# Will this change to a Trainium2 kernel pass its check?

The kernel runs 3 model parts in a row (amd135, samvit, qwen05) on the 8 cores of one Trainium2 chip. It is written with Tile and Bass and kept as a source tree under src/, which a build step joins into one file. The check builds it, runs it in the instruction-level simulator with the race detector on, and compares the outputs with a reference. The source before the change passes.

## The change

~~~diff
--- a/src/common/out.py
+++ b/src/common/out.py
@@ -1,5 +1,6 @@
 from src.common.kinds import ALU
 from src.common.pe import flips, wide
+from src.common.stream import row
 def turn(k, r, part):
     t, s = k.t, k.s
     k.pe.wait_ge(s.mi, 3 * r + 2 + part)
@@ -13,14 +14,16 @@
     first, count = ((0, 4), (4, 2))[part]
     dst = t.mixT[:, first : first + count].rearrange("p c n -> p (c n)")
     k.dve.tensor_copy(dst, t.bank16(2)[:, 0 : 128 * count]).then_inc(s.tm, 1)
-def product(k, r, part, weight, bias=None):
+def product(k, r, part, place, bias=None):
     t, s = k.t, k.s
+    n, _ = place(0)
+    k.pe.wait_ge(s.ld[n % 10], 32 * (n // 10 + 1))
     k.pe.wait_ge(s.tm, 4 * r + 2 * part + 2)
     first, count = ((0, 4), (4, 2))[part]
     for c in range(first, first + count):
         if c == 0 and bias is not None:
             wide(k.pe, t.pair(0), *bias, True, False)
-        last = wide(k.pe, t.pair(0), t.mixT[:, c], weight(c), c == 0 and bias is None, c == 5)
+        last = wide(k.pe, t.pair(0), t.mixT[:, c], row(k, *place(c), 768), c == 0 and bias is None, c == 5)
     if part:
         last.then_inc(s.o, 1)
 def residual(k, r, ready=0):
--- a/src/schedule.py
+++ b/src/schedule.py
@@ -48,17 +48,17 @@
     consts.load_later(k)
     gather.fetch(k, 1)
     stream.fill_all(k, LOADS + 4, second[4:], used[LOADS + 4 :])
+    k.sp.wait_ge(s.pvd, 24)
+    cache.load(k)
     k.sp.wait_ge(s.hx, 16)
     n, loads = sam_config.FIRST_LOAD, list(sam_plan.loads(k))
-    stream.fill_all(k, n, loads[0:4], used[n:])
-    k.sp.wait_ge(s.pvd, 24)
-    cache.load(k)
+    stream.fill_all(k, n, loads[0:2], used[n:])
 def feed_more(k):
     s = k.s
     used = [None] * RING + plan.used(s, 0) + plan.used(s, 1) + sam_plan.used(s)
     n, loads = sam_config.FIRST_LOAD, list(sam_plan.loads(k))
     k.sp.wait_ge(s.xa, 16)
-    stream.fill_all(k, n + 4, loads[4:6], used[n + 4 :])
+    stream.fill_all(k, n + 2, loads[2:6], used[n + 2 :])
     k.sp.wait_ge(s.lpv, 16)
     stream.fill_all(k, n + 6, loads[6:], used[n + 6 :])
     n, loads = q_config.FIRST_LOAD, list(q_plan.loads(k))
@@ -86,7 +86,7 @@
             if r == 0:
                 consts.spread_bias(k)
             attend.emit(k, r)
-            weight = lambda c, r=r: stream.row(k, *plan.narrow(r, plan.WO + c), 768)
+            weight = lambda c, r=r: plan.narrow(r, plan.WO + c)
             out.product(k, r, 0, weight)
             out.turn(k, r, 1)
             out.turned(k, r, 1)
@@ -119,7 +119,7 @@
         swap.send_input(k)
         cache.turn(k)
         sam_attend.emit(k)
-        weight = lambda i: stream.row(k, *sam_plan.narrow(sam_plan.WO + i), 768)
+        weight = lambda i: sam_plan.narrow(sam_plan.WO + i)
         out.product(k, sam_config.ROUND, 0, weight, (sam_qkv.bias(k, sam_config.B_O), k.t.brow))
         out.turn(k, sam_config.ROUND, 1)
         out.turned(k, sam_config.ROUND, 1)
~~~

## Review

The diff changes src/schedule.py and src/common/out.py. What order of loads and waits does src/schedule.py hold before the change?

~~~text
$ cat -n src/schedule.py | sed -n '1,80p'
1	from concourse import mybir
2	from src.amd135 import attend, finish, gather, mlp, plan, qkv
3	from src.amd135.config import EPS, LAYERS, LOADS
4	from src.common import consts, halves, norm, out, pe, stream
5	from src.common.arena import RING
6	from src.common.kinds import BF, CORES, P
7	from src.qwen05 import begin, cache
8	from src.qwen05 import config as q_config
9	from src.qwen05 import finish as q_finish
10	from src.qwen05 import mix as q_mix
11	from src.qwen05 import mlp as q_mlp
12	from src.qwen05 import norm as q_norm
13	from src.qwen05 import out as q_out
14	from src.qwen05 import plan as q_plan
15	from src.qwen05 import qkv as q_qkv
16	from src.qwen05 import scores as q_scores
17	from src.samvit import attend as sam_attend
18	from src.samvit import config as sam_config
19	from src.samvit import finish as sam_finish
20	from src.samvit import mlp as sam_mlp
21	from src.samvit import plan as sam_plan
22	from src.samvit import qkv as sam_qkv
23	from src.samvit import swap
24	AMD135 = """knock ring kg vg kt eye mask maskw vecs cs csr x xb hT ra rb kr qr kT vA qT mE mL mT pT rs4 mix mixT sg hid hidT stat
25	xs brow hank turn mnew tabT vrow gains hank32 cs2 tq tabB kn hB rB pr po"""
26	SAMVIT = "knock ring eye vecs brow hank x xb hT kT vA qT mE mT pT rs4 mix mixT hid hidT stat lnst xs kp vp kn kpos xq hB pr po"
27	QWEN05 = """ring eye vecs turn ones ones32 mnew stat kpos xq pgh pgx yq qx qa qs qm qh qk qc qg qn vt ma mb mc nm d28 qw qwn rq qo mx
28	ph px pt pgt sq hq yp yb yo"""
29	def first_meeting(k):
30	    t, nc = k.t, k.nc
31	    nc.gpsimd.memset(t.knock[:], 0.0)
32	    with k.tc.collective(replica_groups=[list(range(CORES))], shared_outs=[t.knocks[:]], sems=1) as cc:
33	        inc = cc.remote_dma_broadcast_einops(t.knocks[:], t.knock[:], remote_sem=cc.sems[0], repeat="R p f -> S p R f")
34	        cc.wait_inc(cc.sems[0], inc, acquire=[t.knocks[:]], block_collective=True)
35	def feed(k):
36	    s = k.s
37	    used = [None] * RING + plan.used(s, 0) + plan.used(s, 1)
38	    first, second = (list(plan.loads(k, r)) for r in range(LAYERS))
39	    stream.fill_all(k, 0, first[0:1], used)
40	    consts.load_turns(k)
41	    stream.fill_all(k, 1, first[1:4], used[1:])
42	    consts.load_masks(k)
43	    gather.fetch(k, 0)
44	    consts.load_bias(k)
45	    stream.fill_all(k, 4, first[4:], used[4:])
46	    k.sp.wait_ge(s.hx, 8)
47	    stream.fill_all(k, LOADS, second[0:4], used[LOADS:])
48	    consts.load_later(k)
49	    gather.fetch(k, 1)
50	    stream.fill_all(k, LOADS + 4, second[4:], used[LOADS + 4 :])
51	    k.sp.wait_ge(s.hx, 16)
52	    n, loads = sam_config.FIRST_LOAD, list(sam_plan.loads(k))
53	    stream.fill_all(k, n, loads[0:4], used[n:])
54	    k.sp.wait_ge(s.pvd, 24)
55	    cache.load(k)
56	def feed_more(k):
57	    s = k.s
58	    used = [None] * RING + plan.used(s, 0) + plan.used(s, 1) + sam_plan.used(s)
59	    n, loads = sam_config.FIRST_LOAD, list(sam_plan.loads(k))
60	    k.sp.wait_ge(s.xa, 16)
61	    stream.fill_all(k, n + 4, loads[4:6], used[n + 4 :])
62	    k.sp.wait_ge(s.lpv, 16)
63	    stream.fill_all(k, n + 6, loads[6:], used[n + 6 :])
64	    n, loads = q_config.FIRST_LOAD, list(q_plan.loads(k))
65	    stream.fill_all(k, n, loads[0:3], used[n:])
66	    k.sp.wait_ge(s.hx, 24)
67	    stream.fill_all(k, n + 3, loads[3:], used[n + 3 :])
68	def amd135(k):
69	    s = k.s
70	    shared = [d[:, :, :] for d in (*k.keys_all[0].values(), *k.keys_all[1].values(), *k.values_all[0], *k.values_all[1])]
71	    tensors = k.used(AMD135) + shared
72	    with k.tc.tile_critical(done=k.ended(tensors, (s.ep, s.ea, s.ev, s.eg, s.es))):
73	        feed(k)
74	        for r in range(LAYERS):
75	            if r == 0:
76	                pe.warm(k, 5, 18)
77	            norm.rms(k, 2 * r, consts.gain(k, 6 * r), EPS)
78	            if r == 0:
79	                consts.build_turns(k)
80	            qkv.products(k, r)
~~~

src/schedule.py lines 35 to 67 show the sp order of loads and waits. Hazards: rows of WO in a load other than that of place(0), ring slots refilled, sp waits in a new order (deadlock), cache.load after fewer loads, counts of ld. In which loads does the samvit plan put WO?

~~~text
$ cat -n src/samvit/plan.py | sed -n '1,60p'
1	from src.common.stream import blocks, chunks, rows
2	from src.samvit.config import FIRST_LOAD
3	WK, WV, WQ, WO = 0, 6, 12, 18
4	def narrow(c):
5	    return FIRST_LOAD + c // 6, 768 * (c % 6)
6	def up(c, j):
7	    return FIRST_LOAD + 4 + c // 4, 1536 * (c % 4) + 768 * j
8	def down(c):
9	    return (FIRST_LOAD + 5, 3072 + 768 * c) if c < 4 else (FIRST_LOAD + 6, 768 * (c - 4))
10	def loads(k):
11	    w = {n: rows(k.ins["samvit_w_" + n][:, :], 6) for n in ("q", "k", "v", "up")}
12	    wo, wd = chunks(k.ins["samvit_w_o"][:, :]), blocks(k.ins["samvit_w_down"][:, :], 768)
13	    for m in (w["k"], w["v"], w["q"], wo):
14	        yield (0, m[:, 0:3]), (3 * 768, m[:, 3:6])
15	    yield (0, w["up"][:, 0:2]), (2 * 1536, w["up"][:, 2:4])
16	    yield (0, w["up"][:, 4:6]), (2 * 1536, wd[0][:, 0:4])
17	    yield (0, wd[0][:, 4:6]), (2 * 768, wd[1])
18	def used(s):
19	    return [(s.qkv, 7), (s.qkv, 8), (s.qkv, 9), (s.o, 3), (s.gu, 20), (s.dn, 6), (s.dn, 6)]
~~~

The diff shows that the amd135 lambda calls plan.narrow(r, plan.WO + c), for two layers. The wait added in product names the load of place(0) alone. In which loads of the ring does the amd135 plan put the six rows of WO?

~~~text
$ cat -n src/amd135/plan.py | sed -n '1,70p'
1	from src.amd135.config import LOADS
2	from src.common.stream import blocks, chunks, rows
3	WK, WQ, WV, WO = 0, 6, 12, 18
4	def narrow(r, c):
5	    return LOADS * r + c // 6, 768 * (c % 6)
6	def gate(r, c):
7	    return LOADS * r + 4, 1024 * c
8	def up(r, c):
9	    return LOADS * r + 5, 1024 * c
10	def down(r, c):
11	    return LOADS * r + 6, 768 * c
12	def loads(k, r):
13	    w = {n: rows(k.ins["amd135_w_" + n][r], 6) for n in ("q", "k", "v", "gate", "up")}
14	    wo, wd = chunks(k.ins["amd135_w_o"][r]), blocks(k.ins["amd135_w_down"][r], 512)
15	    for m in (w["k"], w["q"], w["v"], wo):
16	        yield (0, m[:, 0:3]), (3 * 768, m[:, 3:6])
17	    for name in ("gate", "up"):
18	        yield (0, w[name][:, 0:3]), (3 * 1024, w[name][:, 3:6])
19	    yield (0, wd[0]), (4 * 768, wd[1])
20	def used(s, r):
21	    return [(s.qkv, 3 * r + i) for i in (1, 2, 3)] + [(s.o, r + 1), (s.gu, 8 * r + 8), (s.gu, 8 * r + 8), (s.dn, 2 * r + 2)]
~~~

The plans answer that c // 6 is 3 for all six rows of WO in both plans, so one load holds them: place(0) covers all. The schedule lines call stream.fill_all with a load number, a list of loads and a list of used waits, without their meaning. Which queue issues a load, and which semaphore and slot does it use?

~~~text
$ cat -n src/common/stream.py | sed -n '1,60p'
1	from src.common.arena import RING
2	def fill_all(k, first, loads, used):
3	    for i, pieces in enumerate(loads):
4	        fill(k, first + i, pieces, used[i])
5	def fill(k, n, pieces, used):
6	    assert len(pieces) == 2
7	    if used is not None:
8	        k.sp.wait_ge(*used)
9	    for at, src in pieces:
10	        rows, width = src.shape[1], src.shape[2]
11	        dst = k.t.ring[: src.shape[0], n % RING, at : at + rows * width].rearrange("p (r w) -> p r w", r=rows)
12	        k.sp.dma_start(dst, src).then_inc(k.s.ld[n % RING], 16)
13	def rows(matrix, count):
14	    return matrix.rearrange("(p c) w -> p c w", c=count)
15	def blocks(matrix, n):
16	    return matrix.rearrange("(j p c) w -> j p c w", p=128, c=n // 128)
17	def chunks(matrix):
18	    return matrix.rearrange("(c p) w -> p c w", p=128)
19	def row(k, n, at, width):
20	    return k.t.ring[:, n % RING, at : at + width]
~~~

The schedule lines show cache.load, from src/qwen05/cache.py, and the diff moves it ahead of the wait on hx 16 and the samvit loads. What memory and semaphores does cache.load use?

~~~text
$ cat -n src/qwen05/cache.py | sed -n '1,70p'
1	def load(k):
2	    t, s = k.t, k.s
3	    past = k.ins["qwen05_k_past"][:, :, :, :].rearrange("b k (p j) e -> p (b k) (j e)", p=128)
4	    for half in range(2):
5	        k.sp.dma_start(t.kn[:, 2 * half : 2 * half + 2], past[:, 2 * half : 2 * half + 2]).then_inc(s.kn, 16)
6	def turn(k):
7	    t, s = k.t, k.s
8	    k.pe.wait_ge(s.kn, 32)
9	    for bk in range(4):
10	        if bk >= 2:
11	            k.pe.wait_ge((s.cka, s.ckv)[bk % 2], 1)
12	        bank = t.bank16(6 + bk % 2)
13	        for j in range(8):
14	            last = k.pe.transpose(bank[:, 128 * j : 128 * j + 128], t.kn[:, bk, 128 * j : 128 * j + 128], t.eye[:, 0])
15	        last.then_inc(s.ck, 1)
16	    k.pe.wait_ge(s.cka, 2)
17	    k.pe.wait_ge(s.ckv, 2)
18	    for bk in range(4):
19	        out = t.kpos[:, bk].rearrange("p j n -> p (j n)")
20	        eng, sem = ((k.act, s.cka), (k.dve, s.ckv))[bk % 2]
21	        eng.wait_ge(s.ck, bk + 1)
22	        (eng.copy if bk % 2 == 0 else eng.tensor_copy)(out, t.bank16(6 + bk % 2)[:, :]).then_inc(sem, 1)
~~~

The schedule lines show sp waits on hx, pvd, xa and lpv, without their incrementers. Which lines in src/ increment or wait on these four?

~~~text
$ grep -rnE 's\.(hx|pvd|xa|lpv|kc|vc)\b' src
src/samvit/mlp.py:24:        pe.wait_ge(s.hx, 24)
src/samvit/swap.py:8:    sends.to_pair(k, t.vp, t.vA[:].rearrange("p h e -> p (h e)"), s.pv, s.lpv)
src/samvit/swap.py:11:    k.pool.wait_ge(s.xa, 16)
src/samvit/finish.py:4:    k.dve.wait_ge(s.xa, 16)
src/samvit/attend.py:66:    last.then_inc(s.pvd, 1)
src/schedule.py:46:    k.sp.wait_ge(s.hx, 8)
src/schedule.py:51:    k.sp.wait_ge(s.hx, 16)
src/schedule.py:54:    k.sp.wait_ge(s.pvd, 24)
src/schedule.py:60:    k.sp.wait_ge(s.xa, 16)
src/schedule.py:62:    k.sp.wait_ge(s.lpv, 16)
src/schedule.py:66:    k.sp.wait_ge(s.hx, 24)
src/schedule.py:114:        norm.layer(k, sam_config.NORM, 0, (s.xa, 16), k.t.xs, sam_config.G_A, sam_config.B_A, sam_config.EPS)
src/schedule.py:135:        for sem, n in ((s.lpk, 16), (s.lpv, 16), (s.ly0, 4), (s.ly1, 4), (s.lhx, 56), (s.lpx, 48)):
src/common/halves.py:6:    jobs = [(flat(t.hB), flat(t.hT), s.hx, 8)]
src/common/softmax.py:31:        k.act.wait_ge(s.pvd, m - KEPT + 1)
src/common/softmax.py:41:    k.dve.wait_ge(s.pvd, done)
src/amd135/mlp.py:22:        pe.wait_ge(s.hx, 8 * r + 8)
src/amd135/columns.py:49:    last.then_inc(s.pvd, 1)
src/amd135/finish.py:7:    exchange.scatter_rows(k, t.xs[:], t.xb[:], s.xa, s.lxa)
src/amd135/gather.py:25:        sp.wait_ge(s.pvd, 12 * r)
src/amd135/gather.py:45:    k.pool.wait_ge(s.pvd, 12 * r + 12)
~~~

In the old order kn is written after hx 16 and pvd 24, in the new order after pvd 24. The schedule lines list kn among the AMD135 tiles, whose memory src/common/arena.py is likely to set. Which offsets does that file give to kn and its neighbours?

~~~text
$ cat -n src/common/arena.py | sed -n '1,80p'
1	from concourse import mybir
2	from src.common.kinds import BF, F32, P
3	BYTES = {BF: 2, F32: 4}
4	RING, SLOT = 10, 6144
5	ROWS = [
6	    ("ring", [RING, SLOT], BF, None),
7	    ("kg", [3, 8, 256], BF, None),
8	    ("vg", [8, 780], BF, None),
9	    ("kt", [6, 1024], BF, None),
10	    ("eye", [3, P], BF, None),
11	    ("mask", [8, 64], BF, None),
12	    ("maskw", [2, P], BF, None),
13	    ("vecs", [96], F32, None),
14	    ("brow", [768], BF, None),
15	    ("cs", [4, 32], F32, None),
16	    ("csr", [4, 32], F32, None),
17	    ("hank", [2, 6, 256], BF, None),
18	    ("turn", [5, P], BF, None),
19	    ("ones", [P], BF, None),
20	    ("ones32", [P], F32, None),
21	    ("mnew", [14], BF, None),
22	    ("tabT", [640], F32, None),
23	    ("vrow", [P], BF, None),
24	    ("gains", [76], BF, None),
25	    ("x", [768], F32, None),
26	    ("xb", [768], BF, None),
27	    ("hT", [6, P], BF, None),
28	    ("ra", [768], BF, None),
29	    ("rb", [768], BF, None),
30	    ("kr", [768], BF, None),
31	    ("qr", [768], BF, None),
32	    ("kT", [6, P], BF, None),
33	    ("vA", [12, 65], BF, None),
34	    ("qT", [6, P], BF, None),
35	    ("mE", [3, 66], BF, None),
36	    ("mL", [6], BF, None),
37	    ("mT", [3, P], BF, None),
38	    ("pT", [4, 2, 512], BF, None),
39	    ("rs4", [3, 4], F32, None),
40	    ("mix", [768], BF, None),
41	    ("mixT", [6, P], BF, None),
42	    ("sg", [2, 512], BF, "@pT"),
43	    ("hid", [2, 768], BF, "@pT+4096"),
44	    ("hidT", [24, P], BF, None),
45	    ("stat", [16], F32, None),
46	    ("lnst", [16], F32, None),
47	    ("hank32", [6, 352], BF, "@hidT"),
48	    ("hB", [6, P], BF, "@kr"),
49	    ("rB", [1], F32, None),
50	    ("pr", [768], F32, "@mix"),
51	    ("po", [768], F32, "@ra"),
52	    ("xs", [768], BF, "@qr"),
53	    ("kp", [2, 768], BF, "@kt"),
54	    ("vp", [2, 780], BF, "@kt+3072"),
55	    ("kn", [4, 1024], BF, "@kg"),
56	    ("kpos", [4, 8, P], BF, "@vg"),
57	    ("xq", [768], BF, "@kg+8192"),
58	    ("pgh", [8, 14], BF, "@pT+6208"),
59	    ("pgx", [8, 14], F32, "@vg+8192"),
60	    ("pgt", [8, P], BF, "@kg+9984"),
61	    ("yq", [8, 112], F32, "@kt"),
62	    ("qx", [7, 2], F32, "@pT"),
63	    ("qa", [7, 2], F32, "@pT+64"),
64	    ("qs", [7, 2], F32, "@pT+128"),
65	    ("qm", [8], F32, "@pT+192"),
66	    ("qh", [7, 2], BF, "@pT+256"),
67	    ("qk", [9, 2], BF, "@pT+320"),
68	    ("qc", [30], F32, "@pT+384"),
69	    ("qg", [14, 2], BF, "@pT+512"),
70	    ("qn", [2], BF, "@pT+576"),
71	    ("vt", [P], BF, "@pT+640"),
72	    ("ma", [28], F32, "@pT+896"),
73	    ("mb", [28], F32, "@pT+1024"),
74	    ("mc", [28], BF, "@pT+1152"),
75	    ("nm", [1], F32, "@pT+1216"),
76	    ("d28", [28], BF, "@pT+1280"),
77	    ("qw", [2, 224], BF, "@pT+1344"),
78	    ("qwn", [2, 14], BF, "@pT+2240"),
79	    ("rq", [28], F32, "@pT+2304"),
80	    ("qo", [7, 2], BF, "@pT+2432"),
~~~

The arena lines show kn at offset 0 of kg, 4 times 1024 elements of 2 bytes, so kg lies under it. The pvd list shows columns as the incrementer in amd135, with an sp wait at line 25 of src/amd135/gather.py. What does gather put on the sp queue, and at what pvd counts?

~~~text
$ cat -n src/amd135/gather.py | sed -n '1,60p'
1	from src.amd135.config import LAYERS, PAIRS, WINDOWS
2	from src.amd135.qkv import PIECES
3	from src.common import exchange
4	from src.common.kinds import BF, P
5	def buffers(k):
6	    shared = lambda name, shape: k.nc.dram_tensor(name, shape, BF, addr_space="Shared")
7	    k.keys_all = [{g: shared(f"keys{r}{g}", [P, 8, 256]) for g in range(1, PIECES)} for r in range(LAYERS)]
8	    k.values_all = [[shared(f"values{r}{w}", [P, 2, 780]) for w in range(WINDOWS)] for r in range(LAYERS)]
9	def keys_and_values(k, r):
10	    t, s = k.t, k.s
11	    if r:
12	        exchange.wait_credits(k, s.crd, r)
13	    for g in range(PIECES):
14	        k.pool.wait_ge(s.kt, 3 * r + g + 1)
15	        piece = t.kT[:, 2 * g : 2 * g + 2].rearrange("p c n -> p (c n)")
16	        exchange.gather(k, k.keys_all[r][g][:, :, :] if g else t.kg[:, 0], piece, s.ka[r][g], s.lk)
17	    k.pool.wait_ge(s.va, r + 1)
18	    for w in range(WINDOWS):
19	        rows = t.vA[32 * w : 32 * w + 32].rearrange("p h e -> p (h e)")
20	        exchange.gather_rows(k, k.values_all[r][w][:, :, :], rows, s.vr[r][w], s.lv)
21	    in_order(k, r)
22	def fetch(k, r):
23	    t, s, sp = k.t, k.s, k.sp
24	    if r:
25	        sp.wait_ge(s.pvd, 12 * r)
26	        sp.wait_ge(s.kl, 6 * r)
27	    for g in range(1, PIECES):
28	        sp.wait_ge(s.ka[r][g], exchange.SHARED)
29	        sp.dma_start(t.kg[:, g], k.keys_all[r][g][:, :, :]).then_inc(s.kf[r][g], 16)
30	    for w in range(WINDOWS):
31	        sp.wait_ge(s.vr[r][w], exchange.SHARED)
32	        sp.dma_start(t.vg[:, 2 * w : 2 * w + 2], k.values_all[r][w][:, :, :]).then_inc(s.vf[r][w], 16)
33	def in_order(k, r):
34	    t, s = k.t, k.s
35	    src = t.kg[:].rearrange("p g r (h b i) -> p g h b r i", h=2, b=8)
36	    for hp in range(PAIRS):
37	        if hp % 2 == 0:
38	            k.pool.wait_ge(arrived(s, r, hp // 2), 16)
39	        out = t.kt[:, hp].rearrange("p (b r i) -> p b r i", b=8, r=8)
40	        k.pool.tensor_copy(out, src[:, hp // 2, hp % 2]).then_inc(s.kl, 1)
41	def arrived(s, r, g):
42	    return s.kf[r][g] if g else s.ka[r][0]
43	def release(k, r):
44	    s = k.s
45	    k.pool.wait_ge(s.pvd, 12 * r + 12)
46	    exchange.give_credits(k, s.crd, s.crl)
~~~

The diff defers samvit loads, and the schedule lines import src/samvit/qkv.py. Which loads does that file wait on, and is WO among them?

~~~text
$ cat -n src/samvit/qkv.py | sed -n '1,75p'
1	from src.common.kinds import ACT, ALU, P
2	from src.common.pe import wide
3	from src.common.stream import row
4	from src.samvit.config import B_K, B_Q8, B_V, NORM
5	from src.samvit.plan import WK, WQ, WV, narrow
6	def arrive(k, c):
7	    n, _ = narrow(c)
8	    k.pe.wait_ge(k.s.ld[n % 10], 32 * (n // 10 + 1))
9	def products(k):
10	    t, s, pe = k.t, k.s, k.pe
11	    pe.wait_ge(s.lb, 64)
12	    pe.wait_ge(s.ht, 2 * NORM + 2)
13	    arrive(k, WK)
14	    turned(k, 0, WK).then_inc(s.qkv, 1)
15	    wide(pe, t.pair(1), bias(k, B_V), t.brow, True, False)
16	    for c in range(6):
17	        if c == 0:
18	            arrive(k, WV)
19	        last = wide(pe, t.pair(1), t.hT[:, c], row(k, *narrow(WV + c), 768), False, c == 5)
20	    last.then_inc(s.qkv, 1)
21	    arrive(k, WQ)
22	    turned(k, 2, WQ).then_inc(s.qkv, 1)
23	def bias(k, r):
24	    return k.t.eye[:, 0, r : r + 1].broadcast_to([P, P])
25	def turned(k, pair, first):
26	    t = k.t
27	    for hp in range(6):
28	        out = t.pair(pair)[:, 128 * hp : 128 * hp + 128]
29	        for c in range(6):
30	            n, at = narrow(first + c)
31	            last = k.pe.matmul(out, row(k, n, at + 128 * hp, 128), t.hT[:, c], start=c == 0, stop=c == 5)
32	    return last
33	def leave(k):
34	    t, s = k.t, k.s
35	    over = lambda col: t.vecs[:, col : col + 6].unsqueeze(2).broadcast_to([P, 6, P])
36	    rows = lambda pair: t.pair(pair)[:, 0:768].rearrange("p (c n) -> p c n", c=6)
37	    k.dve.wait_ge(s.qkv, 7)
38	    k.dve.tensor_tensor(t.kT[:], rows(0), over(B_K), ALU.add).then_inc(s.kt, 1)
39	    k.act.wait_ge(s.qkv, 8)
40	    k.act.copy(t.vA[:, :, 0:64], t.pair(1)[:, 0:768].rearrange("p (h e) -> p h e", e=64)).then_inc(s.va, 1)
41	    k.dve.wait_ge(s.qkv, 9)
42	    k.dve.scalar_tensor_tensor(t.qT[:], rows(2), 0.125, over(B_Q8), ALU.mult, ALU.add).then_inc(s.qt, 1)
~~~

The pvd grep shows line 49 of src/amd135/columns.py as the amd135 incrementer. After which reads of the keys does that run?

~~~text
$ cat -n src/amd135/columns.py | sed -n '1,60p'
1	from src.amd135.config import UNITS, first_unit
2	from src.common import softmax
3	from src.common.pe import add
4	HALVES = (slice(0, 64), slice(64, 128))
5	FIRST = (0, 0, 64, 96)
6	def scores(k, r, g, w):
7	    t, s, pe = k.t, k.s, k.pe
8	    m, n = 12 * r + 4 * g + w, 128 - 32 * w
9	    if w == 0:
10	        pe.wait_ge(s.kl, 6 * r + 2 * g + 2)
11	        pe.wait_ge(s.mxf, UNITS * r + first_unit("T", g) + 1)
12	    pair = softmax.open_columns(k, m)
13	    for hd in range(2):
14	        hp, base = 2 * g + hd, 2 * n * hd
15	        for u in range(2):
16	            for a, h in enumerate(HALVES):
17	                out = pair[:, 512 * a + base + u * n :][:, 0:n]
18	                kb = 2 * w + u
19	                add(pe, out, t.kt[h, hp, 128 * kb : 128 * kb + 128], t.qT[h, hp, 32 * w :], start=hd == 0 and u == 0)
20	        for a in range(2):
21	            out = pair[:, 512 * a + base :][:, 0 : 2 * n]
22	            softmax.add_maxima(k, out, a, hd, t.mT[:, g, 32 * w :], n, 2)
23	    for u in range(2):
24	        for a, h in enumerate(HALVES):
25	            out = pair[:, 512 * a :][:, 0 : 4 * n].rearrange("p (h u n) -> p h u n", h=2, u=2)[:, :, u, 0:32]
26	            one = t.eye[h, 1, 0:32].unsqueeze(1).broadcast_to([64, 2, 32])
27	            last = add(pe, out, t.maskw[h, u], one, stop=u == 1)
28	    last.then_inc(s.st, 1)
29	def values(k, r, g, w):
30	    t, s, pe = k.t, k.s, k.pe
31	    m, lo = 12 * r + 4 * g + w, FIRST[w]
32	    n = 128 - lo
33	    pe.wait_ge(s.ex, m + 1)
34	    if g == 0:
35	        pe.wait_ge(s.vf[r][w], 16)
36	    if w == 0:
37	        pe.wait_ge(s.va, r + 1)
38	        if 3 * r + g:
39	            pe.wait_ge(s.mi, 3 * r + g)
40	    for hd in range(2):
41	        for a in range(2):
42	            hl = 2 * hd + a
43	            v0 = 65 * (4 * g + hl)
44	            for u in range(2):
45	                at = (2 * hd + u) * n
46	                out = t.bank(3)[lo:128, 65 * hl : 65 * hl + 65]
47	                first, end = w == 0 and hl == 0 and u == 0, w == 3 and hl == 3 and u == 1
48	                last = add(pe, out, t.pT[:, m % 4, a, at : at + n], t.vg[:, 2 * w + u, v0 : v0 + 65], start=first, stop=end)
49	    last.then_inc(s.pvd, 1)
~~~

The samvit qkv file does not wait for WO's load: of the ring's loads it waits only on those of WK, WV and WQ. The pool copies at src/amd135/gather.py lines 35 to 40 read kg. Do the readings of kg stand before the last values on PE?

~~~text
$ cat -n src/amd135/attend.py | sed -n '1,70p'
1	from src.amd135 import columns, gather, scores
2	from src.amd135.config import GROUPS, ORDER, WINDOWS
3	from src.common import out, pe, softmax
4	from src.common.kinds import ACT
5	BEHIND = {(0, 0): [7], (0, 1): [8], (0, 2): [9], (0, 3): [10, 11], (1, 0): [12], (1, 1): [13], (1, 2): [14]}
6	def unit(k, r, i):
7	    kind, j = ORDER[i]
8	    if kind == "E" and j % 2 == 0:
9	        k.pe.wait_ge(gather.arrived(k.s, r, j // 2), 16)
10	    {"E": scores.early, "L": scores.late, "T": scores.flip}[kind](k, r, j)
11	def emit(k, r):
12	    s = k.s
13	    k.pe.wait_ge(s.qt, r + 1)
14	    k.pe.wait_ge(s.va, r + 1)
15	    pe.warm(k, 3, 21)
16	    for i in range(7):
17	        unit(k, r, i)
18	        if i in (1, 3, 4, 6):
19	            pe.warm(k, 3, 2)
20	    late = []
21	    for g in range(GROUPS):
22	        for w in range(WINDOWS):
23	            columns.scores(k, r, g, w)
24	            for i in BEHIND.get((g, w), ()):
25	                unit(k, r, i)
26	            for job in late:
27	                columns.values(k, r, *job)
28	            late = [(g, w)]
29	        if g == 2:
30	            out.turn(k, r, 0)
31	    columns.values(k, r, *late[0])
32	    for i, (kind, j) in enumerate(ORDER):
33	        scores.maxima(k, r, kind, j)
34	        if i == 11:
35	            softmax.mixed(k, 3 * r, 0, 12 * r + 4)
36	    softmax.mixed(k, 3 * r + 1, 1, 12 * r + 8)
37	    out.turned(k, r, 0)
38	    softmax.mixed(k, 3 * r + 2, 2, 12 * r + 12)
39	    for g in range(GROUPS):
40	        for w in range(WINDOWS):
41	            softmax.weights(k, 12 * r + 4 * g + w, 128 - 32 * w, 32 if w == 1 else 0)
42	    k.act.preload_act_table(ACT.Silu)
~~~

src/amd135/attend.py issues early and late from src/amd135/scores.py. Do they read kg, and on which engine?

~~~text
$ cat -n src/amd135/scores.py | sed -n '1,50p'
1	from src.amd135.config import UNITS, first_unit
2	from src.common import softmax
3	from src.common.kinds import ALU
4	from src.common.pe import add
5	HALVES = (slice(0, 64), slice(64, 128))
6	def keys_of(t, hp, first):
7	    at = 128 * (hp % 2) + first
8	    return t.kg[:, hp // 2, :, at : at + 64]
9	def early(k, r, hp):
10	    t, s = k.t, k.s
11	    n = UNITS * r + first_unit("E", hp)
12	    banks = [softmax.open_unit(k, n + a) for a in range(2)]
13	    keys = keys_of(t, hp, 0)
14	    for a, h in enumerate(HALVES):
15	        add(k.pe, banks[a], t.qT[h, hp], keys[h], start=True)
16	    for a, h in enumerate(HALVES):
17	        add(k.pe, banks[a], t.eye[h, 1], t.mask[h], stop=True).then_inc(s.mx, 1)
18	def late(k, r, hp):
19	    t, s = k.t, k.s
20	    n = UNITS * r + first_unit("L", hp)
21	    bank = softmax.open_unit(k, n)
22	    keys = keys_of(t, hp, 64)
23	    for h in HALVES:
24	        add(k.pe, bank[h], t.qT[h, hp, 64:128], keys[h], start=True)
25	    for h in HALVES:
26	        last = add(k.pe, bank[h], t.eye[h, 1, 0:64], t.mask[h], stop=True)
27	    last.then_inc(s.mx, 1)
28	def flip(k, r, g):
29	    t, s = k.t, k.s
30	    n = UNITS * r + first_unit("T", g)
31	    k.pe.wait_ge(s.mxf, UNITS * r + first_unit("L", 2 * g + 1) + 1)
32	    bank = softmax.open_unit(k, n)
33	    softmax.flip_maxima(k, bank, g, 192)
34	    for a in range(2):
35	        late = t.eye[:, 0, 64 * a : 64 * a + 64]
36	        last = add(k.pe, bank[64 * a : 64 * a + 2, 128:192], t.mL[:, 2 * g : 2 * g + 2], late, start=True, stop=True)
37	    last.then_inc(s.mx, 1)
38	def maxima(k, r, kind, i):
39	    t, s, v = k.t, k.s, k.dve
40	    n = UNITS * r + first_unit(kind, i)
41	    if kind == "E":
42	        for a in range(2):
43	            softmax.row_maxima(k, n + a, softmax.column(t, i // 2, a, i % 2, 1))
44	    elif kind == "L":
45	        softmax.row_maxima(k, n, t.mL[:, i : i + 1])
46	    else:
47	        v.wait_ge(s.mx, n + 1)
48	        bank = t.bank(n % softmax.RING)
49	        v.tensor_copy(t.mT[0:66, i, :], bank[0:66, 0:128]).then_inc(s.mt, 1)
50	        v.wait_ge(s.mt, 3 * r + i + 1)
~~~

PE reads kg in early and late (scores.py 8 to 24), which attend.py issues before the last values; the pool copies feed scores by kl.

## Verdict

1. The change issues kn's load after pvd 24 but before hx 16, defers samvit loads 16 and 17 until xa 16, and makes product wait on WO's ld.
2. WO: no ld wait covered it in samvit's qkv.py; the kn wait (cache.py 8) behind load 17 on sp likely did. Now product waits on the load of place(0). narrow in both plans gives c // 6 = 3, so one load holds all six rows: 3, 10, 17.
3. Counts: load 13 follows (o, 1) and load 20 follows (o, 2), both after product's waits.
4. kn lies on kg bytes 0 to 8192 (arena.py 55), the heaviest risk. kg's readers are the pool copies (gather.py 35-40), ordered by kl 12 at columns.py 10, and PE's early and late, issued before the last values (attend.py 16-31). That values increments pvd to 24, so the sp wait covers both.
5. Ring: the used entries are still indexed by load: 14 and 15 (gu, 8), 16 (dn, 2), 17 (qkv, 4).
6. Order: pvd 24 needs nothing that sp issues later; xa comes from amd135's finish; samvit's PE waits on load 16 explicitly (qkv.py 21).
7. Result: passes.

Forecast: passes.

## The check

~~~text
tile_stack_amd135_samvit_qwen05.py: 43 modules, 1747 lines
Relative error of output 0 in the simulator: 5.972e-03
Relative error of output 1 in the simulator: 7.598e-03
Relative error of output 2 in the simulator: 8.243e-03
1 passed
~~~

## What the pass rests on

The check passed, with relative errors of 5.972e-03, 7.598e-03 and 8.243e-03. The lines read give the samvit product one tie to load 17, the new ld wait, since load 17 now follows xa 16 rather than preceding kn's load on sp. Does the kernel fail without that wait, and on which core and line?

The ld wait in product orders PE's reads of WO after the DMA that fills its ring slot. Before the change samvit's load 17 stood ahead of kn's load on sp, and cache.turn waited for kn. Now load 17 is issued in feed_more behind xa 16, and the PE waits on ld read in samvit's qkv.py name loads 14, 15 and 16. Without the wait, nothing read orders the matmuls on slot 7 after load 17's writes, so the race detector should report a data race. In amd135, loads 3 and 10 still precede the fetches of keys and values on sp.

~~~diff
--- a/src/common/out.py
+++ b/src/common/out.py
@@ -17,7 +17,6 @@
 def product(k, r, part, place, bias=None):
     t, s = k.t, k.s
     n, _ = place(0)
-    k.pe.wait_ge(s.ld[n % 10], 32 * (n // 10 + 1))
     k.pe.wait_ge(s.tm, 4 * r + 2 * part + 2)
     first, count = ((0, 4), (4, 2))[part]
     for c in range(first, first + count):
~~~

Data race: the race detector should raise RaceCondition on the ring in samvit, between sp's DMA of load 17 into slot 7 and a PE matmul of the output product.

~~~text
tile_stack_amd135_samvit_qwen05.py: 43 modules, 1746 lines
E   concourse.bass_interp.WorkerRaceCondition: Worker process crashed during simulation: 1 (exit code 1), 2 (exit code 1), 3 (exit code 1), 4 (exit code 1), 5 (exit code 1), 6 (exit code 1), 7 (exit code 1), 8 (exit code 1)
E   Worker 1 raised bass_rust.RaceCondition: Single-core race (core 0)
E   READ(timed_kernel/ring_94) without proper synchronization with prior op WRITE(timed_kernel/ring_94) that updates ld7 to 48, but this READ only waited on ld7 >= 32. The prior op is SDMA packets on HWDGE queue of SP (qSPDynamicHW) engines 0,1,2,3,4,5,6,7,8,9,10,11,12,13,14,15 (#72 on engine 0).
E   Prior Instruction I-3468 :  SP DMACopy wait:S[qkv]>=4 out=[dt.bfloat16@timed_kernel/ring_94_set+43008:[[61440, 128], [768, 3], [1, 768]]] in=[dt.bfloat16@samvit_w_o_set:[[768, 128], [98304, 3], [1, 768]]] queue=qSPDynamicHW mode=Copy oob_is_err=True cce_op=AluOpType.bypass single_packet=False ant_dge_precooked=True  update:S[ld7]+=16 layer=timed_kernel
E   Current Instruction I-5019 :  PE Matmult out=[dt.float32@pair0_set:[[1024, 128], [1, 512]]] in=[dt.bfloat16@timed_kernel/ring_94_set+43008:[[61440, 128], [1, 512]], dt.bfloat16@timed_kernel/mixT_129_set:[[768, 128], [1, 128]]] start_tensor_calc=False stop_tensor_calc=False tile_size=(128, 128) tile_position=(0, 0)  layer=timed_kernel
E   Prior WRITE AP: PhysicalAccessPattern(ap=[[61440, 128], [768, 3], [1, 768]], offset=43008, dtype=dt.bfloat16, dynamic_ap_info=None, memref='timed_kernel/ring_94', memsetref='timed_kernel/ring_94_set', shape_register=None, bass_ap=None)
E   Current READ AP: PhysicalAccessPattern(ap=[[61440, 128], [1, 512]], offset=43008, dtype=dt.bfloat16, dynamic_ap_info=None, memref='timed_kernel/ring_94', memsetref='timed_kernel/ring_94_set', shape_register=None, bass_ap=None)
E   Shadow view of prior WRITE:1111
E   Shadow view of current READ:911
E   Prior Instruction Traceback:
E     File "test_sim_stack_amd135_samvit_qwen05.py", line 1161, in test_tile_stack_amd135_samvit_qwen05
E       _rtest()
E     File "test_sim_stack_amd135_samvit_qwen05.py", line 867, in test_tile_stack_amd135_samvit_qwen05
E       _ret = tile_stack_amd135_samvit_qwen05_kernel(tc, ins, outs)
E     File "src/main.py:20, in tile_stack_amd135_samvit_qwen05_kernel
E       schedule__run(common_ctx__Ctx(tc, ins, outs))
E     File "src/schedule.py:174, in schedule__run
E       schedule__samvit(k)
E     File "src/schedule.py:112, in schedule__samvit
E       schedule__feed_more(k)
E     File "src/schedule.py:61, in schedule__feed_more
E       common_stream__fill_all(k, n + 2, loads[2:6], used[n + 2 :])
E     File "src/common/stream.py:4, in common_stream__fill_all
E       common_stream__fill(k, first + i, pieces, used[i])
E     File "src/common/stream.py:12, in common_stream__fill
E       k.sp.dma_start(dst, src).then_inc(k.s.ld[n % common_arena__RING], 16)
E   Current Instruction Traceback:
E     File "test_sim_stack_amd135_samvit_qwen05.py", line 1161, in test_tile_stack_amd135_samvit_qwen05
E       _rtest()
E     File "test_sim_stack_amd135_samvit_qwen05.py", line 867, in test_tile_stack_amd135_samvit_qwen05
E       _ret = tile_stack_amd135_samvit_qwen05_kernel(tc, ins, outs)
E     File "src/main.py:20, in tile_stack_amd135_samvit_qwen05_kernel
E       schedule__run(common_ctx__Ctx(tc, ins, outs))
E     File "src/schedule.py:174, in schedule__run
E       schedule__samvit(k)
E     File "src/schedule.py:123, in schedule__samvit
E       common_out__product(k, samvit_config__ROUND, 0, weight, (samvit_qkv__bias(k, samvit_config__B_O), k.t.brow))
E     File "src/common/out.py:25, in common_out__product
E       last = common_pe__wide(k.pe, t.pair(0), t.mixT[:, c], common_stream__row(k, *place(c), 768), c == 0 and bias is None, c == 5)
E     File "src/common/pe.py:3, in common_pe__wide
E       pe.matmul(dst[:, 0:512], lhsT, rhs[:, 0:512], start=start, stop=stop)
E   caused by RuntimeError: in instruction I-5019: OpDebugInfo(OpDebugInfoData { op_name: None, tensorizer_id: None, filename: Some("tile_stack_amd135_samvit_qwen05.py"), lineno: Some(203), bass_funcname: Some("common_pe__wide"), kernel_name: Some("test_tile_stack_amd135_samvit_qwen05:timed_kernel"), 
E   (The other workers' errors are in this exception's `raised`, and on stderr.)
1 failed
~~~

## Why

The changed src/schedule.py issues samvit load 17, the w_o weights in ring slot 7, in feed_more, after kn's load, and product in src/common/out.py makes PE wait for ld7 to reach 64. With that wait the check passed. Without it every worker crashed, and worker 1 raised RaceCondition: PE's matmul in product read slot 7 of the ring after a wait for ld7 at 32 alone, while SP's prior write takes ld7 to 48. The runs do not isolate the earlier kn load over kg; its wait for pvd 24 stayed in both.

In these versions, samvit's output product held where PE first waited on load 17 itself or, as in the source before the change, on kn's load issued behind it on SP's queue, and it failed where kn's load went ahead of load 17 and product had no ld wait.

Read before the verdict: src/schedule.py:1-80, src/samvit/plan.py:1-60, src/amd135/plan.py:1-70, src/common/stream.py:1-60, src/qwen05/cache.py:1-70, src/common/arena.py:1-80, src/amd135/gather.py:1-60, src/samvit/qkv.py:1-75, src/amd135/columns.py:1-60, src/amd135/attend.py:1-70, src/amd135/scores.py:1-50.
